# Will this change to a Trainium2 kernel pass its check?

The kernel runs 4 model parts in a row (aimv2, gmlpb, mamba370, rnnt) on the 8 cores of one Trainium2 chip. It is written with Tile and Bass and kept as a source tree under src/, which a build step joins into one file. The check builds it, runs it in the instruction-level simulator with the race detector on, and compares the outputs with a reference. The source before the change passes.

## The change

~~~diff
--- a/src/aimv2/attention.py
+++ b/src/aimv2/attention.py
@@ -102,7 +102,7 @@
         columns = vectors.turn(k, k.bank[1:3])
         lane, c = turned[2]
         lane.hold(nc.tensor, c)
-        warm(k, k.bank[3], 9)
+        warm(k, k.bank[3], 7)
         finished(k, "goff", *added[2:])
         finished(k, ["wsum", "wdiag", "prow"], (k.pe, counts[3]))
         finished(k, "wposT", *turned[2:])
--- a/src/aimv2/dense.py
+++ b/src/aimv2/dense.py
@@ -51,7 +51,7 @@
         counts = [first_sums(k, 0, bank, cols=cols, late=(gate_up.GROUPS[-1][0], ready[-1])) for bank, cols in pieces]
         sums = gate_up.later(k, 0, (k.bank[1], k.bank[2]))
         ready = dense_in.norm_in(k, [(lambda i=i, p=p: first_out(k, 0, *p, counts[i]), p[1]) for i, p in enumerate(pieces)], k.bank[4])
-        k.stream.issue("wout1")
+        k.stream.issue("down11")
         nc.scalar.preload_act_table_set(GELU)
         left = gate_up.later_out(k, 0, (k.bank[1], k.bank[2]), sums)
         k.io[0].hold(nc.tensor, rows)
--- a/src/aimv2/down.py
+++ b/src/aimv2/down.py
@@ -15,13 +15,10 @@
 def first_sums(k, *args, **kwargs):
     Feed(first_pieces(k, *args, **kwargs)).drain()
     return k.pe.n
-def first_part(k, bank):
-    finished(k, ["x1_0", "x1p"], (k.dve, k.dve(k.nc.vector.tensor_tensor(k["x1p"][:], bank[0:ABC, :], k["x1_0"][:, 512:1024], ALU.add))))
 def first_out(k, n, bank, cols=slice(0, 512), count=None):
     k.pe.hold(k.nc.vector, count)
     place = slice(512 * n + cols.start, 512 * n + cols.stop)
-    x = k["x1p"][:, cols] if n else k["x1_0"][:, place]
-    c = k.dve(k.nc.vector.tensor_tensor(k["y0_0"][:, place], bank[0:ABC, cols], x, ALU.add))
+    c = k.dve(k.nc.vector.tensor_tensor(k["y0_0"][:, place], bank[0:ABC, cols], k["x1_0"][:, place], ALU.add))
     finished(k, "y0_0", (k.dve, c))
     return c
 def rest_sums(k, bank, lo, hi):
--- a/src/aimv2/plan.py
+++ b/src/aimv2/plan.py
@@ -39,7 +39,6 @@
     "hid": (W + 32768, [128, 22, OWN], BF16),
     "sg0": (W + 39808, [128, 3, OWN], BF16),
     "sg1": (W + 40768, [128, 3, OWN], BF16),
-    "x1p": (W + 39808, [ABC, 512], F32),
     "dth": (W + 15488, [128, 5, D], BF16),
     "dpart": (W + 39808, [128, 5, D], F32),
     "xo_0": (W + 59136, [ABC, DIM], BF16),
--- a/src/common/outputs.py
+++ b/src/common/outputs.py
@@ -24,16 +24,15 @@
             k.nc.sync.dma_start(out=to, in_=fro)
 def gather_early(k, after):
     with k.tc.issue_after(after.ins):
-        return gather(k, ("y1_all", 768, 512, _tokens(k["y1"], ABC)))
-def store_early(k, y1):
+        return gather(k, ("y1_all", 768, 512, _tokens(k["y1"], ABC)), ("y0_all", 768, 1024, _tokens(k["y0_0"], ABC)))
+def store_early(k, y1, y0):
     mark = k.nc.dram_tensor("mark", [1, 16], BF16)
-    with k.tc.issue_after(k.nc.sync.dma_start(out=mark[:, :], in_=k["recv5_1"][0:1, 0, 0, 0:16]).ins):
+    with k.tc.issue_after(k.nc.sync.dma_start(out=mark[:, :], in_=k["recv5_1"][0:1, 0, 0:16]).ins):
         store(k, k.outs[1], y1[:])
+        store(k, k.outs[0][0:768, :], y0[:])
 def late(k, after):
     with k.tc.issue_after(after.ins):
-        y0, y2, rest, y3 = gather(k, ("y0_all", 768, 1024, _tokens(k["y0_0"], ABC)), ("y2_all", 512, 1024, _tokens(k["y2"], AB)),
-                                  ("y0_rest", 512, 1024, _last(k["y0_1"])), ("y3_all", 480, 512, _halves(k["y3"])))
-    store(k, k.outs[0][0:768, :], y0[:])
+        y2, rest, y3 = gather(k, ("y2_all", 512, 1024, _tokens(k["y2"], AB)), ("y0_rest", 512, 1024, _last(k["y0_1"])), ("y3_all", 480, 512, _halves(k["y3"])))
     store(k, k.outs[2], y2[:])
     store(k, k.outs[0][768:1280, :], rest[:])
     store(k, k.outs[3], y3[:], by=None)
--- a/src/common/vectors.py
+++ b/src/common/vectors.py
@@ -2,13 +2,13 @@
 from src.common.arena import CONST, RECV
 from src.common.dims import BF16, F32, SEQ
 from src.common.pe import flip, flip_out
-FIRST = {"gmlpb_g_a0": 0, "gmlpb_b_a0": 4, "mamba370_g_a": 8, "mamba370_g_o": 16, "taps": 18, "rnnt_g_m": 34, "rnnt_b_m": 38, "rnnt_b_mup": 42,
-         "rnnt_b_in": 58, "rnnt_b_o": 70, "aimv2_g_m": 74}
-ROWS = 82
+FIRST = {"gmlpb_g_a0": 0, "gmlpb_b_a0": 4, "mamba370_g_a": 8, "mamba370_g_o": 16, "taps": 32, "rnnt_g_m": 48, "rnnt_b_m": 52, "rnnt_b_mup": 56,
+         "rnnt_b_in": 72, "rnnt_b_o": 84, "aimv2_g_m": 88, "own_g_o": 96}
+ROWS = 98
 DT_BIAS, A_LOG, SKIP, B_S = slice(0, 4), slice(4, 8), slice(8, 10), slice(10, 202)
 PLAN = {
     "rows": (CONST + 3488, [ROWS, 128], BF16),
-    "cols": (CONST + 1280, [128, ROWS], F32),
+    "cols": (CONST + 768, [128, ROWS], F32),
     "urows": (CONST + 4032, [14, 128], BF16),
     "ucols": (CONST + 4384, [128, 14], F32),
     "brows": (RECV + 10240, [65, 202], BF16),
@@ -30,7 +30,9 @@
     for row, cols in ((0, slice(0, 128)), (32, slice(0, 64)), (64, slice(64, 128))):
         k.pool(nc.gpsimd.memset(k["blhs"][row:row + 1, cols], 1.0))
     for name, lo in FIRST.items():
-        if name != "taps":
+        if name == "own_g_o":
+            lane.dma(start(out=rows[lo:lo + 2, :], in_=ins["mamba370_g_o"][bass.ds(pid * 256, 256)].rearrange("(k p) -> k p", p=128)))
+        elif name != "taps":
             src = ins[name].rearrange("(k p) -> k p", p=128)
             lane.dma(start(out=rows[lo:lo + src.shape[0], :], in_=src))
     taps, lo = ins["mamba370_taps"], FIRST["taps"]
--- a/src/gmlpb/dense_out.py
+++ b/src/gmlpb/dense_out.py
@@ -1,5 +1,5 @@
 from src.aimv2 import gate_up
-from src.aimv2.down import first_part, first_pieces, release, rest_out, rest_sums
+from src.aimv2.down import first_out, release, rest_out, rest_sums
 from src.common.dims import ABC, ALU, LN_EXP
 from src.common.pe import Feed, warm
 from src.common.section import behind, finished, section
@@ -20,6 +20,9 @@
                 for i in range(2):
                     half = slice(64 * i, 64 * i + 64)
                     dve.hold(nc.tensor, dve(nc.vector.tensor_tensor(prod[half, tiles], k["recv3_1"][half].rearrange("p (j i) t -> p i j t", i=2)[:, i], u[half, tiles], ALU.mult)))
+            if g == 0:
+                dve.hold(nc.sync)
+                k.stream.issue("down12")
             for t in range(4 * g, 4 * g + 4):
                 mm = nc.tensor.matmul(k.bank[5][0:ABC, :], prod[:, t, :], k[f"wout{t // 6}"][:, t % 6, :], start=False, stop=t == 11)
         c = pe(mm)
@@ -30,19 +33,17 @@
         pe.hold(nc.vector, c)
         added = dve(nc.vector.tensor_tensor(y[:], k.bank[5][0:ABC, :], k["y0_0"][:, 0:512], ALU.add))
         finished(k, "y1", (dve, added))
-        first = Feed(first_pieces(k, 1, k.bank[7], 0, 16))
-        first.take(8)
+        k.first.take(8)
         sent = norm_in(k, added, k.bank[6])
         finished(k, "send4", (dve, sent))
         dve.hold(nc.tensor, multiplied)
         copied = turned(k, added, k.bank[1])
         finished(k, "y1T", (k.act, copied))
-        first.drain()
+        k.first.drain()
         summed = pe.n
         rest = Feed(rest_sums(k, k.bank[0], 0, 8))
         rest.drain()
-        pe.hold(nc.vector, summed)
-        first_part(k, k.bank[7])
+        first_out(k, 1, k.bank[7], count=summed)
         summed = pe.n
         release(k, 0)
         last = warm(k, k.bank[4], 1, 64)
--- a/src/gmlpb/plan.py
+++ b/src/gmlpb/plan.py
@@ -8,7 +8,7 @@
     "y1": (W + 15552, [ABC, DIM], BF16),
     "wposT": (W + 20480, [128, CORES, T], BF16),
     "goff": (W + 41728, [128, 2, T], F32),
-    "wsum": (CONST + 1632, [ABC, CORES], F32),
+    "wsum": (CONST + 4448, [ABC, CORES], F32),
     "wdiag": (W + 51200, [ABC + 1, CORES, ABC], BF16),
     "brow": (W + 47872, [128, HALF], BF16),
     "gxn": (W + 50976, [ABC, DIM], BF16),
--- a/src/gmlpb/spatial.py
+++ b/src/gmlpb/spatial.py
@@ -1,5 +1,7 @@
 from src.aimv2 import gate_up
+from src.aimv2.down import first_pieces
 from src.common.dims import ALU
+from src.common.pe import Feed
 from src.common.section import behind, finished, section
 from src.gmlpb.config import parts
 from src.mamba370.weights import tap_diagonals
@@ -17,7 +19,7 @@
                     if not started:
                         started = True
                         pe.hold(nc.sync, pe(mm))
-                        k.stream.issue("down10")
+                        k.stream.issue("wout1")
                 pe.hold(nc.vector, pe(mm))
                 out, off = (t.rearrange("p (c t) -> p c t", c=4) for t in (ps[:, 0:384], k["goff"][:, q, 384 * th:384 * th + 384]))
                 copied.append((k.dve, k.dve(nc.vector.scalar_tensor_tensor(k[f"send3_{q}"][:, 4 * th:4 * th + 4, :], out, k["ucols"][:, 12 + q:13 + q], off, ALU.mult, ALU.add))))
@@ -30,7 +32,8 @@
         tap_diagonals(k)
         k.dve.hold(nc.tensor, copied[1][1])
         sums = gate_up.later(k, 2, k.bank[0:2])
-        pe.hold(nc.sync, sums[0])
-        k.stream.issue("down11")
         gate_up.later_tanh(k, 2, k.bank[0], sums[0])
+        k.first = Feed(first_pieces(k, 1, k.bank[7]))
+        k.first.take(4)
+        finished(k, "bank7", (pe, sums[1]))
 
--- a/src/main.py
+++ b/src/main.py
@@ -18,8 +18,6 @@
         "mamba370_dt_bias": (EIGHT,),
         "mamba370_a_log": (EIGHT,),
         "mamba370_skip": (EIGHT,),
-        "mamba370_g_o": (EIGHT,),
-        "mamba370_w_o": (EIGHT, None),
         "rnnt_h0": (EIGHT, None),
     }
 def tile_stack_aimv2_gmlpb_mamba370_rnnt_kernel(tc, ins, outs):
--- a/src/mamba370/loads.py
+++ b/src/mamba370/loads.py
@@ -6,8 +6,10 @@
 def _pg(k):
     return [((ALL, ALL, slice(0, 256)), k.ins["mamba370_w_u"][:, 2048:2304].rearrange("(k p) n -> p k n", p=128)),
             ((ALL, ALL, slice(256, 260)), k.ins["mamba370_w_dt"].rearrange("(k p) n -> p k n", p=128))]
-def _out(k):
-    return [(ALL, k.ins["mamba370_w_o"].rearrange("(f p) n -> p f n", p=128))]
+def _out(h):
+    return lambda k: [(ALL, k.ins["mamba370_w_o"][1024 * h:1024 * h + 1024, 0:512].rearrange("(k p) n -> p k n", p=128))]
+def _own(k):
+    return [(ALL, k.ins["mamba370_w_o"][bass.ds(k.core * 256, 256), 512:1024].rearrange("(f p) n -> p f n", p=128))]
 W_IN = [("wzv", [128, 2, 8, 256], _zv), ("wpg", [128, 8, 260], _pg), ("wf", [128, 4, 772], None)]
-W_OUT = [("mwo", [128, 2, 1024], _out)]
+W_OUT = [*[(f"mwo{h}", [128, 8, 512], _out(h)) for h in range(2)], ("mwos", [128, 2, 512], _own)]
 
--- a/src/mamba370/mix.py
+++ b/src/mamba370/mix.py
@@ -45,9 +45,9 @@
         s.mark(f"R{h}", k.pe, last)
     def finish(self, f):
         k, s = self.k, self.s
-        gated = k[f"gated{f}"][:].rearrange("p c l -> p (c l)")
+        send = k[f"send5_{f}"][:].rearrange("p c l -> p (c l)")
         s.need(k.nc.vector, f"R{2 * f}", f"R{2 * f + 1}", f"Uz{f}")
-        for out, mix, gate in zip(cores(gated), time(self.acc[f][:]), cores(k["zs"][:, f, :])):
+        for out, mix, gate in zip(cores(send), time(self.acc[f][:]), cores(k["zs"][:, f, :])):
             last = k.nc.vector.tensor_tensor(out, mix, gate, ALU.mult)
         s.mark(f"F{f}", k.dve, last)
 
--- a/src/mamba370/own.py
+++ b/src/mamba370/own.py
@@ -1,7 +1,8 @@
-from src.common.dims import AB, ALU, BF16, CORES
+from src.common.dims import AB, ACT, ALU, BF16, CORES
 from src.common.pe import flip, flip_out, mm
 from src.common.norms import rstd
 from src.common.section import finished
+from src.common.vectors import column
 from src.mamba370.config import INNER
 def norm_in(k, ready, bank):
     nc, dve, act, y, st = k.nc, k.dve, k.act, k["y1"], k["mstats"]
@@ -17,14 +18,38 @@
     view, c = flip(k, bank, k["y1"][0:AB, :], AB, 4)
     k.pe.hold(k.nc.scalar, c)
     return k.act(k.nc.scalar.copy(k["y1T"][:], view))
-def scale(k, bank):
+def gains(k, tiles, engine, lane):
+    k.stream.ready(engine, *sorted({f"mwo{t // 8}" for t in tiles}))
+    for t in tiles:
+        w, g = k[f"mwo{t // 8}"][:, t % 8], column(k, "mamba370_g_o", 16)[:, t:t + 1]
+        last = engine.activation(w, w, ACT.Copy, scale=g) if engine is k.nc.scalar else engine.tensor_scalar(w, w, g, None, ALU.mult)
+    return lane, lane(last)
+def squares(k):
+    nc, (m0, m1) = k.nc, (k[f"recv5_{f}"] for f in range(2))
+    first = k.act(nc.scalar.activation(k["sq"][:, 0], m0[:], ACT.Square))
+    return first, k.dve(nc.vector.tensor_tensor(k["sq"][:, 1], m1[:], m1[:], ALU.mult))
+def scale(k, squared, bank):
+    for f, lane in enumerate((k.act, k.dve)):
+        lane.hold(k.nc.tensor, squared[f])
+        for c in range(CORES):
+            last = mm(k, bank[:, 0:AB], k["ones"][:], k["sq"][:, f, c, :], f == c == 0, f == 1 and c == CORES - 1)
+    return rstd(k, k["mrs"][:], bank[:, 0:AB], [(k.pe, k.pe(last))], 1 / INNER)
+def w_out(k, bank):
+    out = _tiles(bank)
+    for f in range(2):
+        for c in range(CORES):
+            for t in range(4):
+                tile = 2 * c + f
+                last = mm(k, out[:, t], k[f"mwo{tile // 8}"][:, tile % 8, 128 * t:128 * t + 128], k[f"recv5_{f}"][:, c, :], f == c == t == 0, f == 1 and c == 7)
+        if f:
+            k.pe(last)
+        yield
+    for h in range(2):
+        k.stream.release(f"mwo{h}", k.pe, k.pe.n)
+def add_up(k, piece, bank):
+    out = _tiles(bank)[:, 2 * piece:2 * piece + 2]
     for c in range(CORES):
-        last = mm(k, bank[:, 0:AB], k["ones"][:], k["recv5_1"][:, c, 2, :], c == 0, c == CORES - 1)
-    return rstd(k, k["mrs"][:], bank[:, 0:AB], [(k.pe, k.pe(last))], 1 / INNER)
-def add_up(k, piece, bank):
-    out = _tiles(bank)[:, 2 * (piece % 2):2 * (piece % 2) + 2]
-    for c in range(CORES):
-        last = mm(k, out, k["ident"][:], k[f"recv5_{piece}"][:, c, 0:2, :], piece % 2 == c == 0, c == CORES - 1)
+        last = mm(k, out, k["ident"][:], k[f"recvb_{piece}"][:, c, :, :], piece == c == 0, c == CORES - 1)
     return k.pe(last)
 def _tiles(bank):
     return bank[:, 0:4 * AB].rearrange("p (t a) -> p t a", t=4)
--- a/src/mamba370/partial.py
+++ b/src/mamba370/partial.py
@@ -1,35 +1,26 @@
-from src.common.dims import ACT, ALU
+from src.common.dims import ALU
 from src.common.vectors import column
-PIECES = ((0, 1), (2, 3), (4, 5), (6, 7))
-BANKS = ((1, "Uz1"), (2, "Uz0"), (5, "X2"), (7, "vd"), (3, "F0"), (6, "X3"), (4, "F1"), (1, "O0"))
+BANKS = ((3, "F0"), (6, "X3"), (4, "F1"), (1, "Uz1"))
 class Partial:
     def __init__(self, k, s):
         self.k, self.s = k, s
     def gain(self):
         k, nc = self.k, self.k.nc
-        k.stream.ready(nc.vector, "mwo")
+        k.stream.ready(nc.vector, "mwos")
         for f in range(2):
-            last = nc.vector.tensor_scalar(k["mwo"][:, f], k["mwo"][:, f], column(k, "mamba370_g_o", 2)[:, f:f + 1], None, ALU.mult)
+            last = nc.vector.tensor_scalar(k["mwos"][:, f], k["mwos"][:, f], column(k, "own_g_o", 2)[:, f:f + 1], None, ALU.mult)
         self.s.mark("wo", k.dve, last)
-    def product(self, t, *features):
+    def product(self, t):
         k, s, nc = self.k, self.s, self.k.nc
         number, reader = BANKS[t]
         s.need(nc.tensor, "wo", reader)
-        for f in features:
+        for f in range(2):
             s.need(nc.tensor, f"F{f}")
-            last = nc.tensor.matmul(k.bank[number][:], k["mwo"][:, f, 128 * t:128 * t + 128], k[f"gated{f}"][:].rearrange("p c l -> p (c l)"), start=f == 0, stop=f == 1)
+            last = nc.tensor.matmul(k.bank[number][:], k["mwos"][:, f, 128 * t:128 * t + 128], k[f"send5_{f}"][:].rearrange("p c l -> p (c l)"), start=f == 0, stop=f == 1)
         s.mark(f"Y{t}", k.pe, last)
     def out(self, t, engine, lane):
         k, s = self.k, self.s
         s.need(engine, f"Y{t}")
         copy = engine.copy if engine is k.nc.scalar else engine.tensor_copy
-        s.mark(f"O{t}", lane, copy(k[f"send5_{t // 2}"][:, :, t % 2, :], k.bank[BANKS[t][0]][:].rearrange("p (c l) -> p c l", c=8)))
-    def square(self, f):
-        k, s = self.k, self.s
-        s.need(k.nc.scalar, f"F{f}", "L3")
-        s.mark(f"Q{f}", k.act, k.nc.scalar.activation(k[f"msq{f}"][:], k[f"gated{f}"][:], ACT.Square))
-    def squares(self):
-        k, s = self.k, self.s
-        s.need(k.nc.vector, "Q0", "Q1")
-        s.mark("Q", k.dve, k.nc.vector.tensor_tensor(k["send5_1"][:, :, 2, :], k["msq0"][:], k["msq1"][:], ALU.add))
+        s.mark(f"O{t}", lane, copy(k[f"sendb_{t // 2}"][:, :, t % 2, :], k.bank[BANKS[t][0]][:].rearrange("p (c l) -> p c l", c=8)))
 
--- a/src/mamba370/plan.py
+++ b/src/mamba370/plan.py
@@ -32,18 +32,15 @@
     "th1": (W + 1024, [128, T], BF16),
     "th2": (W + 2048, [128, T], BF16),
     "th3": (W + 3072, [128, T], BF16),
-    "gated0": (EXTRA + 6144, [128, CORES, AB], BF16),
-    "gated1": (EXTRA + 7168, [128, CORES, AB], BF16),
-    "msq0": (W + 30720, [128, CORES, AB], BF16),
-    "msq1": (W + 31744, [128, CORES, AB], BF16),
-    "send5_0": (W + 24576, [128, CORES, 2, AB], BF16),
-    "send5_1": (W + 26624, [128, CORES, 3, AB], BF16),
-    "send5_2": (W, [128, CORES, 2, AB], BF16),
-    "send5_3": (W + 2048, [128, CORES, 2, AB], BF16),
-    "recv5_0": (RECV, [128, CORES, 2, AB], BF16),
-    "recv5_1": (RECV + 2048, [128, CORES, 3, AB], BF16),
-    "recv5_2": (RECV + 5120, [128, CORES, 2, AB], BF16),
-    "recv5_3": (RECV + 12800, [128, CORES, 2, AB], BF16),
+    "send5_0": (EXTRA + 6144, [128, CORES, AB], BF16),
+    "send5_1": (EXTRA + 7168, [128, CORES, AB], BF16),
+    "recv5_0": (RECV + 12800, [128, CORES, AB], BF16),
+    "recv5_1": (RECV + 13824, [128, CORES, AB], BF16),
+    "sendb_0": (W, [128, CORES, 2, AB], BF16),
+    "sendb_1": (W + 2048, [128, CORES, 2, AB], BF16),
+    "recvb_0": (RECV, [128, CORES, 2, AB], BF16),
+    "recvb_1": (RECV + 2048, [128, CORES, 2, AB], BF16),
+    "sq": (W + 26624, [128, 2, CORES, AB], BF16),
     "y2": (W + 22528, [AB, DIM], BF16),
     "y1T": (W + 19712, [128, 4, AB], BF16),
     "mrs": (W + 6144, [128, AB], F32),
--- a/src/mamba370/sequence.py
+++ b/src/mamba370/sequence.py
@@ -1,10 +1,9 @@
-from src.aimv2.down import first_out, first_pieces
 from src.common.lanes import Steps
-from src.common.pe import Feed, warm
+from src.common.pe import warm
 from src.common.section import behind, finished, section
-from src.mamba370 import link, steps
+from src.mamba370 import link, own, steps
 from src.mamba370.mix import Mix
-from src.mamba370.partial import PIECES, Partial
+from src.mamba370.partial import Partial
 from src.mamba370.project import Project, in_order
 from src.rnnt.loads import biases
 EXP = "exp_and_others"
@@ -16,7 +15,7 @@
         p, mix, part = Project(k, s), Mix(k, s, bank[5:7]), Partial(k, s)
         in_order(k, s)
         s.need(nc.sync, "in4")
-        k.stream.issue("rup0")
+        k.stream.issue("rin1")
         rows = biases(k, k.io[0])
         p.dense("3", bank[1])
         steps.sizes(k, s, bank[7])
@@ -35,7 +34,6 @@
         p.evac("1", *act)
         p.conv("2", bank[3])
         steps.rows_out(k, s, bank[7])
-        part.gain()
         p.conv("3", bank[4])
         p.tanh("2")
         mix.spread(0)
@@ -83,39 +81,27 @@
         mix.join(2)
         mix.far(3)
         mix.product(2)
-        tail = Feed(first_pieces(k, 1, bank[0], 16))
-        s.need(nc.tensor, "behind")
-        tail.take(3)
         p.silu("z0")
         mix.finish(0)
-        part.square(0)
-        for t in range(4):
-            part.product(t, 0)
         mix.join(3)
         mix.product(3)
         mix.finish(1)
-        tail.drain()
-        summed = k.pe.n
-        part.square(1)
+        part.gain()
+        gained = [own.gains(k, tiles, *engine) for tiles, engine in ((range(0, 5), dve), (range(10, 14), act))]
         for t in range(4):
-            part.product(t, 1)
-        part.out(0, *dve)
-        part.out(1, *act)
-        part.squares()
-        part.out(2, *dve)
-        part.out(3, *act)
-        for t in range(4, 8):
-            part.product(t, 0, 1)
+            part.product(t)
             part.out(t, *(act if t % 2 else dve))
-        first_out(k, 1, bank[0], count=summed)
+        gained += [own.gains(k, tiles, *engine) for tiles, engine in ((range(5, 10), dve), (range(14, 16), act))]
+        for h in range(2):
+            finished(k, f"mwo{h}", *gained)
         finished(k, "pre", s.at["C0"])
         finished(k, "u", s.at["K1"])
         finished(k, [f"th{n}" for n in range(4)], s.at["Uz0"])
         finished(k, "bmd", (k.io[0], rows))
-        for i, tiles in enumerate(PIECES):
-            finished(k, f"send5_{i}", *[s.at[f"O{t}"] for t in tiles], *([s.at["Q"]] if i == 1 else []))
-        k.stream.release("mwo", *s.at["Y7"])
+        for f in range(2):
+            finished(k, f"send5_{f}", s.at[f"F{f}"])
+            finished(k, f"sendb_{f}", s.at[f"O{2 * f}"], s.at[f"O{2 * f + 1}"])
+        k.stream.release("mwos", *s.at["Y3"])
         behind(k)
-        s.need(nc.tensor, "O3")
         warm(k, k.bank[7], 1)
 
--- a/src/rnnt/last.py
+++ b/src/rnnt/last.py
@@ -4,7 +4,7 @@
 from src.common.section import behind, finished, section
 from src.mamba370 import own
 from src.rnnt import drive, loop, mlp
-LOADS = {2: "rdn0", 5: "rdn1"}
+LOADS = {0: "rup0", 2: "rup1", 4: "rdn0", 6: "rdn1"}
 def last(k):
     nc = k.nc
     with section(k, "last"):
@@ -13,14 +13,14 @@
         state = loop.first(k, k.bank[5])
         drive.biases(k, state)
         first_n = loop.early(k, state)
-        k.pe.hold(nc.sync, first_n)
-        k.stream.issue("rup1")
         padded = k.pool(nc.gpsimd.memset(k["trC"][:], 0.0))
-        own.add_up(k, 0, k.bank[2])
-        scale = own.scale(k, k.bank[3])
-        summed = own.add_up(k, 1, k.bank[2])
+        squared = own.squares(k)
+        product = Feed(own.w_out(k, k.bank[2]))
+        product.take()
+        scale = own.scale(k, squared, k.bank[3])
+        product.drain()
         nc.scalar.preload_act_table_set(SIGMOID)
-        ready = own.add(k, scale, k.bank[2], summed, "y2T0")
+        ready = own.add(k, scale, k.bank[2], k.pe.n, "y2T0")
         driven = drive.drive(k, ready)
         k.pool.hold(nc.vector, padded)
         at, rest = {}, Feed(rest_sums(k, k.bank[0], 8, 22))
@@ -31,7 +31,7 @@
             if i in (0, 4):
                 at["rows"] = own.rows(k, at.get("second", ready), k.bank[2], f"y2T{i // 4}")
             if i in (1, 2):
-                at["sums"] = own.add_up(k, i + 1, k.bank[3])
+                at["sums"] = own.add_up(k, i - 1, k.bank[3])
             if i:
                 rest.take(1)
             if i == 7:
--- a/src/schedule.py
+++ b/src/schedule.py
@@ -11,16 +11,17 @@
 from src.rnnt.last import last
 from src.rnnt import loads as rnnt_loads
 LOADS = [*gmlpb_loads.POSITION, *aimv2_loads.FIRST, mamba_loads.W_IN[0], gmlpb_loads.W_OUT[0], *mamba_loads.W_IN[1:], *aimv2_loads.DOWN[0],
-         *gmlpb_loads.W_IN, gmlpb_loads.W_OUT[1], *aimv2_loads.DOWN[1][:2], *mamba_loads.W_OUT, aimv2_loads.DOWN[1][2], *rnnt_loads.GATES[2:],
+         *gmlpb_loads.W_IN, *aimv2_loads.DOWN[1][:2], gmlpb_loads.W_OUT[1], aimv2_loads.DOWN[1][2], *mamba_loads.W_OUT, *rnnt_loads.GATES[2:],
          *rnnt_loads.GATES[:2], *rnnt_loads.DENSE]
 SLOT = [*range(14), 1,
         0, 14, 2, 3,
         4, 5, 6,
         7, 0, 2,
-        8, 9, 10,
-        13, 11,
-        2, 12, 7, 14,
-        1, 8, 0, 3, 9]
+        8, 9,
+        10, 11,
+        13, 12, 0,
+        2, 7, 1, 14,
+        10, 3, 4, 8, 0]
 def run(k):
     attention(k)
     turn = "R e S t -> S e R t"
@@ -34,11 +35,10 @@
     arrived = k.nc.gpsimd.tensor_copy(k["ghalf"][0:1, 0:1], k["recv4"][0:1, 0, 0, 0:1])
     early = outputs.gather_early(k, arrived)
     sequence(k)
-    part = lambda i: (k[f"recv5_{i}"][:], k[f"send5_{i}"][:], "R p S q l -> S p R q l")
-    exchange.send(k, part(0), part(1))
-    arrived = k.nc.gpsimd.tensor_copy(k["ghalf"][0:1, 1:2], k["recv5_1"][0:1, 0, 0, 0:1])
+    exchange.send(k, *[(k[f"recv5_{f}"][:], k[f"send5_{f}"][:], "R p S l -> S p R l") for f in range(2)])
+    arrived = k.nc.gpsimd.tensor_copy(k["ghalf"][0:1, 1:2], k["recv5_1"][0:1, 0, 0:1])
     with k.tc.issue_after(arrived.ins):
-        exchange.send(k, part(2), part(3))
+        exchange.send(k, *[(k[f"recvb_{i}"][:], k[f"sendb_{i}"][:], "R p S q l -> S p R q l") for i in range(2)])
     outputs.store_early(k, *early)
     last(k)
     outputs.late(k, arrived)
~~~

## Review

The diff renumbers LOADS and SLOT in src/schedule.py and moves several stream.issue calls (down11, down12, wout1, rin1, rup0). How do LOADS and SLOT stand there, and what does the schedule run between the sections?

~~~text
$ cat -n src/schedule.py | sed -n '1,60p'
1	from src.aimv2 import loads as aimv2_loads
2	from src.aimv2.attention import attention
3	from src.aimv2.dense import dense
4	from src.common import exchange, outputs
5	from src.common.dims import ABC
6	from src.gmlpb import loads as gmlpb_loads
7	from src.gmlpb.dense_out import dense_out
8	from src.gmlpb.spatial import spatial
9	from src.mamba370 import loads as mamba_loads
10	from src.mamba370.sequence import sequence
11	from src.rnnt.last import last
12	from src.rnnt import loads as rnnt_loads
13	LOADS = [*gmlpb_loads.POSITION, *aimv2_loads.FIRST, mamba_loads.W_IN[0], gmlpb_loads.W_OUT[0], *mamba_loads.W_IN[1:], *aimv2_loads.DOWN[0],
14	         *gmlpb_loads.W_IN, gmlpb_loads.W_OUT[1], *aimv2_loads.DOWN[1][:2], *mamba_loads.W_OUT, aimv2_loads.DOWN[1][2], *rnnt_loads.GATES[2:],
15	         *rnnt_loads.GATES[:2], *rnnt_loads.DENSE]
16	SLOT = [*range(14), 1,
17	        0, 14, 2, 3,
18	        4, 5, 6,
19	        7, 0, 2,
20	        8, 9, 10,
21	        13, 11,
22	        2, 12, 7, 14,
23	        1, 8, 0, 3, 9]
24	def run(k):
25	    attention(k)
26	    turn = "R e S t -> S e R t"
27	    exchange.send(k, (k["recv1a"][:], k["send1a"][:], turn), (k["recv1b"][:], k["send1b"][:], turn))
28	    dense(k)
29	    exchange.send(k, (k["recv2"][0:ABC], k["gvn"][:].rearrange("p (s f) -> p s f", s=8), "R t S f -> S t R f"))
30	    spatial(k)
31	    exchange.send(k, *[(k[f"recv3_{q}"][:], k[f"send3_{q}"][:], "R f S t -> S f R t") for q in range(2)])
32	    dense_out(k)
33	    exchange.send(k, (k["recv4"][:], k["send4"][:], "R p q l -> S p R q l"))
34	    arrived = k.nc.gpsimd.tensor_copy(k["ghalf"][0:1, 0:1], k["recv4"][0:1, 0, 0, 0:1])
35	    early = outputs.gather_early(k, arrived)
36	    sequence(k)
37	    part = lambda i: (k[f"recv5_{i}"][:], k[f"send5_{i}"][:], "R p S q l -> S p R q l")
38	    exchange.send(k, part(0), part(1))
39	    arrived = k.nc.gpsimd.tensor_copy(k["ghalf"][0:1, 1:2], k["recv5_1"][0:1, 0, 0, 0:1])
40	    with k.tc.issue_after(arrived.ins):
41	        exchange.send(k, part(2), part(3))
42	    outputs.store_early(k, *early)
43	    last(k)
44	    outputs.late(k, arrived)
~~~

The diff calls k.stream.issue, ready and release with new names. Where over the whole of src/ is the stream defined, issued, awaited and released?

~~~text
$ grep -rnE 'stream\.|class Stream|Stream\(' src
src/main.py:27:    k.stream = Stream(k, schedule.LOADS, schedule.SLOT)
src/aimv2/down.py:10:        k.stream.ready(nc.tensor, f"down{n}{f // 8}")
src/aimv2/down.py:31:            k.stream.ready(nc.tensor, f"down{n}{f // 8}")
src/aimv2/down.py:40:            k.stream.release(f"down{n}{j}", k.pe, k.pe.n)
src/aimv2/project.py:12:            k.stream.ready(nc.tensor, f"wo{h // 4}")
src/aimv2/project.py:28:                k.stream.release(f"wo{j}", k.pe, c)
src/aimv2/dense.py:17:        k.stream.issue("wout0")
src/aimv2/dense.py:23:        k.stream.issue("wpg")
src/aimv2/dense.py:32:        k.stream.take(nc.vector)
src/aimv2/dense.py:40:                k.stream.issue(ISSUE[g])
src/aimv2/dense.py:54:        k.stream.issue("wout1")
src/aimv2/attention.py:43:        k.stream.issue("gate4")
src/aimv2/gate_up.py:20:            k.stream.ready(k.nc.tensor, name)
src/aimv2/gate_up.py:28:                k.stream.release(f"{m}{f // 4}", k.pe, k.pe.n)
src/aimv2/gate_up.py:30:                k.stream.release("gu5", k.pe, k.pe.n)
src/common/section.py:6:    k.stream.restart()
src/common/stream.py:4:class Stream:
src/gmlpb/dense_in.py:28:        k.stream.ready(nc.tensor, name)
src/gmlpb/dense_in.py:53:            k.stream.ready(nc.tensor, *[name for name, *_ in pieces])
src/gmlpb/dense_in.py:61:        k.stream.release(f"win{j}", pe, pe.n)
src/gmlpb/dense_out.py:13:        k.stream.ready(nc.tensor, "wout0", "wout1")
src/gmlpb/dense_out.py:29:            k.stream.release(f"wout{h}", pe, c)
src/gmlpb/offset.py:6:    k.stream.ready(nc.scalar, name)
src/gmlpb/offset.py:18:        k.stream.release(f"wp{h}", k.pool, c)
src/gmlpb/position.py:8:        k.stream.ready(g, name)
src/gmlpb/position.py:14:            k.stream.release(name, k.pool, c)
src/gmlpb/spatial.py:20:                        k.stream.issue("down10")
src/gmlpb/spatial.py:34:        k.stream.issue("down11")
src/mamba370/partial.py:10:        k.stream.ready(nc.vector, "mwo")
src/mamba370/sequence.py:19:        k.stream.issue("rup0")
src/mamba370/sequence.py:71:        k.stream.release("wf", k.pe, k.pe.n)
src/mamba370/sequence.py:117:        k.stream.release("mwo", *s.at["Y7"])
src/mamba370/weights.py:11:    k.stream.ready(nc.vector, name)
src/mamba370/weights.py:19:    k.stream.release(name, dve, dve(last), last=part > 0)
src/rnnt/drive.py:15:    k.stream.ready(nc.tensor, "rin0", "rin1")
src/rnnt/drive.py:25:        k.stream.release(f"rin{h}", pe, pe.n)
src/rnnt/last.py:17:        k.stream.issue("rup1")
src/rnnt/last.py:30:                k.stream.issue(LOADS[i])
src/rnnt/loop.py:26:    k.stream.ready(k.nc.tensor, "rback0", "rback1")
src/rnnt/loop.py:60:        k.stream.release(f"rback{h}", pe, pe.n)
(43 lines in all)
~~~

The grep showed 40 of its 43 lines and put the class at src/common/stream.py:4. The schedule lines show LOADS and SLOT as parallel lists and gather_early placed after recv4. What do issue, ready, take and release do: does issue start loads up to a name, and on which semaphores?

~~~text
$ cat -n src/common/stream.py | sed -n '1,75p'
1	from src.common.arena import RING, SLOT, SLOTS
2	from src.common.lanes import Lane
3	from src.common.section import finished
4	class Stream:
5	    def __init__(self, k, loads, slots):
6	        self.k, self.loads, self.next = k, loads, 0
7	        self.lane = [Lane(k.tc, f"slot{s}") for s in range(SLOTS + 1)]
8	        self.slot = {load[0]: s for load, s in zip(loads, slots, strict=True)}
9	        self.holder, self.freed = {}, set()
10	        self.credit, self.arrival = {}, {}
11	        k.lanes += self.lane
12	        k.loose |= set(self.lane)
13	    def restart(self):
14	        self.credit, self.arrival = {}, {}
15	    def take(self, engine):
16	        name, shape, _ = self.loads[self.next]
17	        s = self.slot[name]
18	        old = self.holder.get(s)
19	        assert old is None or old in self.freed, f"{name} would overwrite {old}, which is still in use"
20	        for lane, count in self.credit.pop(s, ()):
21	            lane.hold(engine, count)
22	        self.holder[s] = name
23	        self.next += 1
24	        return self.k.place(name, RING + SLOT * s, shape)
25	    def issue(self, upto):
26	        k = self.k
27	        while upto not in self.holder.values() or self.holder[self.slot[upto]] != upto:
28	            name, _, parts = self.loads[self.next]
29	            t, lane = self.take(k.nc.sync), self.lane[self.slot[name]]
30	            for where, src in parts(k):
31	                lane.dma(k.nc.sync.dma_start(out=t[where], in_=src))
32	            self.arrival[name] = lane.n
33	            finished(k, name, (lane, lane.n))
34	    def ready(self, engine, *names):
35	        for name in names:
36	            if name in self.arrival:
37	                self.lane[self.slot[name]].hold(engine, self.arrival[name])
38	    def release(self, name, lane, count, last=True):
39	        s = self.slot[name]
40	        arrived = [(self.lane[s], self.arrival[name])] if name in self.arrival else []
41	        finished(self.k, name, *arrived, (lane, count))
42	        if last:
43	            self.credit[s] = ((lane, count),)
44	            self.freed.add(name)
~~~

The class at src/common/stream.py:4 takes LOADS and SLOT. Which names, shapes and counts do the FIRST and DOWN load lists of src/aimv2 hold?

~~~text
$ grep -rnE '^(POSITION|FIRST|DOWN|W_IN|W_OUT|GATES|DENSE|ISSUE|GROUPS|    \[\(|    \(")|\[\(f?"|\(f"[a-z]+\{|"(gate|up|gu|wo|wp|win|wout|rin|rback|rup|rdn|down)[0-9{]*"|^[A-Z_]+ = |^(W|CONST|RECV|EXTRA|SLOTS?)\b' src
src/main.py:10:EIGHT = ("core_a", "core_b", "hbm")
src/aimv2/down.py:4:TILES = 22
src/aimv2/down.py:40:            k.stream.release(f"down{n}{j}", k.pe, k.pe.n)
src/aimv2/norm.py:4:ON_DVE = (1, 4, 7)
src/aimv2/norm.py:5:ON_ACT = (5, 7, 9)
src/aimv2/norm.py:6:ROOTS = {0: 1, 1: 2, 2: 3, 3: 4, 4: 6, 6: 8, 8: 10}
src/aimv2/config.py:3:TILES = 10
src/aimv2/config.py:4:CHUNKS = {"0a": (0, 256), "0b": (256, 256), "1": (512, 512), "2": (1024, 256)}
src/aimv2/config.py:5:BLOCKS = [(0, 512), (512, 512), (1024, 256)]
src/aimv2/config.py:6:VTILES = [(0, 4), (4, 4), (8, 2)]
src/aimv2/config.py:7:CLASSES = [(0, 0, 480, "send1a", 0, 8, 0, A), (0, 480, 32, "send1a", 0, 8, A, B), (1, 0, 256, "send1a", 0, 8, AB, C),
src/aimv2/project.py:28:                k.stream.release(f"wo{j}", k.pe, c)
src/aimv2/plan.py:6:PLAN = {
src/aimv2/dense.py:11:ISSUE = {1: "down01", 2: "win1", 4: "win2", 5: "win0"}
src/aimv2/dense.py:17:        k.stream.issue("wout0")
src/aimv2/dense.py:54:        k.stream.issue("wout1")
src/aimv2/attention.py:14:WEIGHTS = {1: "k", 2: "q", 3: "v"}
src/aimv2/attention.py:15:FRONT = ("SQ0", "SQ1", "RT0", "SC0", "RT1", "T0", "SC1", "T1", "D0", "SQ2", "Wk", "D1", "RT2", "SC2", "k0a", "SQ3", "T2", "Wq", "RT3", "Ek0a",
src/aimv2/attention.py:21:BACK = ("S0_0", "CN0", "S0_1", "B0_0", "B0_1", "M4_0", "X0_0", "R4_0", "V8", "X0_1", "M5_0", "R5_0", "V9", "S0_2", "EV2", "B0_2", "M6_0", "X0_2",
src/aimv2/attention.py:43:        k.stream.issue("gate4")
src/aimv2/loads.py:3:ALL = slice(None)
src/aimv2/loads.py:7:    return lambda k: [((ALL, i), k.ins[f"aimv2_w_{m}"][:, lo:lo + n].rearrange("(k p) n -> p k n", p=128)) for i, m in enumerate(("gate", "up"))]
src/aimv2/loads.py:10:FIRST = [(f"wo{j}", [128, 4, 1024], _cols("aimv2_w_o", 0, 1024, 512 * j, 512 * j + 512)) for j in range(2)]
src/aimv2/loads.py:12:    FIRST += [(f"{m}{_j}", [128, 8, 512], _cols(f"aimv2_w_{m}", 512 * _j, 512)) for m in ("gate", "up")]
src/aimv2/loads.py:13:FIRST += [("gu5", [128, 2, 8, 256], _two(2560, 256))]
src/aimv2/loads.py:14:DOWN = [[(f"down{n}{j}", [128, 8, 512], _down(n, j, cnt)) for j, cnt in enumerate((8, 8, 6))] for n in range(2)]
src/aimv2/attend.py:5:PAIRS = ((0, 1), (2, 3))
src/aimv2/attend.py:6:SUMS = (4, 5)
src/aimv2/qkv.py:3:BANK = {"k0a": 2, "q0a": 3, "k0b": 2, "q0b": 3, "k1": 2, "k2": 3, "q1": 2, "q2": 6}
src/aimv2/qkv.py:4:VBANK = (4, 5, 4)
src/aimv2/gate_up.py:3:AHEAD = [(0, 3), (3, 3)]
src/aimv2/gate_up.py:4:WHOLE = [(6, 2)]
src/aimv2/gate_up.py:5:PART = [(8, 5), (13, 5), (18, 4)]
src/aimv2/gate_up.py:6:GROUPS = AHEAD + WHOLE + PART
src/aimv2/gate_up.py:7:LATER = [(8, 4), (12, 5), (17, 5)]
src/aimv2/gate_up.py:8:FIRST, LAST, ALL = (0, ABC), (ABC, D), (0, OWN)
src/aimv2/gate_up.py:13:    return "gu5", k["gu5"][:, which, :, 128 * (f - 20):128 * (f - 20) + 128]
src/aimv2/gate_up.py:27:            for m in ("gate", "up") if f < 20 else ():
src/aimv2/gate_up.py:30:                k.stream.release("gu5", k.pe, k.pe.n)
src/schedule.py:13:LOADS = [*gmlpb_loads.POSITION, *aimv2_loads.FIRST, mamba_loads.W_IN[0], gmlpb_loads.W_OUT[0], *mamba_loads.W_IN[1:], *aimv2_loads.DOWN[0],
(110 lines in all)
~~~

The stream lines show that issue loads entries in LOADS order up to the name, that take asserts the old holder was released and, when called from issue, holds the SP queue on the release counts of this section, and that restart empties those counts. Moving issues therefore depends on release times. When does gate_up release gate, up and gu5, and which banks does later use?

~~~text
$ cat -n src/aimv2/gate_up.py | sed -n '1,80p'
1	from src.common.dims import ABC, ACT, ALU, D, OWN
2	from src.common.lanes import Ring
3	AHEAD = [(0, 3), (3, 3)]
4	WHOLE = [(6, 2)]
5	PART = [(8, 5), (13, 5), (18, 4)]
6	GROUPS = AHEAD + WHOLE + PART
7	LATER = [(8, 4), (12, 5), (17, 5)]
8	FIRST, LAST, ALL = (0, ABC), (ABC, D), (0, OWN)
9	def _weight(k, which, f):
10	    if f < 20:
11	        name = f"{('gate', 'up')[which]}{f // 4}"
12	        return name, k[name][:, :, 128 * (f % 4):128 * (f % 4) + 128]
13	    return "gu5", k["gu5"][:, which, :, 128 * (f - 20):128 * (f - 20) + 128]
14	def _sums(k, pair, tiles, tokens, width, free=True):
15	    (f0, cnt), (t0, n) = tiles, tokens
16	    for f in range(f0, f0 + cnt):
17	        counts = []
18	        for which in range(2):
19	            name, w = _weight(k, which, f)
20	            k.stream.ready(k.nc.tensor, name)
21	            at = width * (f - f0) + (t0 if width == OWN else 0)
22	            for kt in range(8):
23	                last = k.nc.tensor.matmul(pair[which][:, at:at + n], w[:, kt, :], k["h2T"][:, kt, t0:t0 + n], start=kt == 0, stop=kt == 7)
24	            if f == f0 + cnt - 1 or f % 4 == 3:
25	                counts.append(k.pe(last))
26	        if free and (f % 4 == 3 or f == 21):
27	            for m in ("gate", "up") if f < 20 else ():
28	                k.stream.release(f"{m}{f // 4}", k.pe, k.pe.n)
29	            if f == 21:
30	                k.stream.release("gu5", k.pe, k.pe.n)
31	    return counts
32	def ahead(k, g, pair):
33	    _sums(k, pair, AHEAD[g], LAST, OWN, False)
34	def later(k, g, pair):
35	    return _sums(k, pair, LATER[g], LAST, D)
36	def _tokens(g, bank):
37	    return bank[:, 0:D * LATER[g][1]].rearrange("p (i t) -> p i t", t=D)
38	def later_tanh(k, g, bank, count):
39	    k.pe.hold(k.nc.scalar, count)
40	    k.dve.hold(k.nc.scalar)
41	    return k.act(k.nc.scalar.activation(k["dth"][:, 0:LATER[g][1]], _tokens(g, bank), ACT.Tanh, scale=0.5))
42	def later_mul(k, g, pair, count=0):
43	    nc, (f0, cnt) = k.nc, LATER[g]
44	    part = k["dpart"][:, 0:cnt]
45	    k.dve(nc.vector.scalar_tensor_tensor(part, k["dth"][:, 0:cnt], 1.0, _tokens(g, pair[0]), ALU.add, ALU.mult))
46	    k.pe.hold(nc.vector, count)
47	    k.dve.hold(nc.vector)
48	    return k.dve(nc.vector.scalar_tensor_tensor(k["hid"][:, f0:f0 + cnt, ABC:OWN], part, 0.5, _tokens(g, pair[1]), ALU.mult, ALU.mult))
49	def later_out(k, g, pair, counts):
50	    k.act.hold(k.nc.vector, later_tanh(k, g, pair[0], counts[0]))
51	    return later_mul(k, g, pair, counts[1])
52	def gate_up(k, ready, behind):
53	    nc, act, dve, hid = k.nc, k.act, k.dve, k["hid"]
54	    banks = Ring([(k.bank[2 * i], k.bank[2 * i + 1]) for i in range(2)])
55	    for lane, c in ready:
56	        lane.hold(nc.tensor, c)
57	    sg_read = {}
58	    for g, (f0, cnt) in enumerate(GROUPS):
59	        pair = banks.take(nc.tensor)
60	        tokens, width = (FIRST, OWN) if g < 2 else (ALL, OWN) if g < 3 else (FIRST, ABC)
61	        read = _sums(k, pair, (f0, cnt), tokens, width, g < 3)
62	        sg = k[f"sg{g % 2}"][:].rearrange("p i t -> p (i t)")[:, 0:width * cnt].rearrange("p (i t) -> p i t", t=width)
63	        view = [p[:, 0:width * cnt].rearrange("p (i t) -> p i t", t=width) for p in pair]
64	        k.pe.hold(nc.scalar, read[0])
65	        if g >= 2:
66	            dve.hold(nc.scalar, sg_read[g - 2])
67	        c = act(nc.scalar.activation(sg, view[0], ACT.Silu))
68	        act.hold(nc.vector, c)
69	        k.pe.hold(nc.vector, read[1])
70	        sg_read[g] = dve(nc.vector.tensor_tensor(hid[:, f0:f0 + cnt, 0:width], sg, view[1], ALU.mult))
71	        banks.give((act, c), (dve, sg_read[g]))
72	        behind(g)
73	    return [sg_read[g] for g in range(len(GROUPS))]
~~~

The pattern search did not show the slots of every list. Which places does the arena have, and which memory lines stand in the aimv2 plan, in consts and in vectors?

~~~text
$ grep -rnE '^(POSITION|W_IN|W_OUT|GATES|DENSE|ARENA|RING|SLOT|SLOTS|CONST|RECV|EXTRA|W|[A-Z_]+, [A-Z_, ]+) *\+?=|^ +"[a-z0-9_A-Z]+": \((CONST|RECV|EXTRA) ' src
src/aimv2/config.py:2:T, DIM, SCALE = 1280, 1024, 0.088388348
src/aimv2/plan.py:5:XN, PT = 4, 8
src/aimv2/plan.py:24:    "send1a": (RECV + 14848, [128, 8, ABC], BF16),
src/aimv2/plan.py:25:    "send1b": (EXTRA + 6144, [128, 8, D], BF16),
src/aimv2/plan.py:26:    "mx": (CONST + 5216, [128, 10, 4], F32),
src/aimv2/plan.py:27:    "nm": (CONST + 5376, [128, 10], F32),
src/aimv2/plan.py:28:    "rinv": (CONST + 5440, [128, 12], F32),
src/aimv2/plan.py:30:    "recv1b": (RECV + 1536, [128, 8, D], BF16),
src/aimv2/gate_up.py:8:FIRST, LAST, ALL = (0, ABC), (ABC, D), (0, OWN)
src/schedule.py:16:SLOT = [*range(14), 1,
src/common/arena.py:5:CONST = 0
src/common/arena.py:6:RECV = 6 * KB
src/common/arena.py:8:RING = 86 * KB
src/common/arena.py:9:SLOT = 8 * KB
src/common/arena.py:10:SLOTS = 14
src/common/arena.py:11:EXTRA = RING + SLOT * SLOTS
src/common/dims.py:3:ACT, ALU, AX = mybir.ActivationFunctionType, mybir.AluOpType, mybir.AxisListType
src/common/dims.py:5:LN_EXP, SILU, GELU, SIGMOID = "natural_log_exp_and_others", "silu_and_others", "gelu_apprx_tanh_and_others", "sigmoid_and_others"
src/common/dims.py:6:STEPS, SEQ = 10, 6
src/common/dims.py:7:A, B, C, D = 60, 4, 32, 64
src/common/dims.py:8:AB, ABC, OWN = A + B, A + B + C, A + B + C + D
src/common/consts.py:5:    "ones": (CONST + 256, [128, 128], BF16),
src/common/consts.py:6:    "causal": (CONST + 512, [128, 128], BF16),
src/common/consts.py:7:    "eps": (CONST + 2944, [128, 1], F32),
src/common/consts.py:8:    "fold": (CONST + 2976, [128, 128], F32),
src/common/consts.py:9:    "scrap": (CONST + 5184, [128, 1], F32),
src/common/consts.py:10:    "causalf": (CONST + 5504, [128, 128], F32),
src/common/consts.py:11:    "onef": (CONST + 6016, [128, 1], F32),
src/common/consts.py:12:    "heads": (CONST + 6048, [12, 4], BF16),
src/common/vectors.py:8:DT_BIAS, A_LOG, SKIP, B_S = slice(0, 4), slice(4, 8), slice(8, 10), slice(10, 202)
src/common/vectors.py:10:    "rows": (CONST + 3488, [ROWS, 128], BF16),
src/common/vectors.py:11:    "cols": (CONST + 1280, [128, ROWS], F32),
src/common/vectors.py:12:    "urows": (CONST + 4032, [14, 128], BF16),
src/common/vectors.py:13:    "ucols": (CONST + 4384, [128, 14], F32),
src/common/vectors.py:14:    "brows": (RECV + 10240, [65, 202], BF16),
src/common/vectors.py:15:    "blhs": (RECV + 10752, [65, 128], BF16),
src/common/vectors.py:16:    "spread": (CONST + 4672, [128, 202], BF16),
src/common/vectors.py:17:    "prow": (RECV + 8704, [128, 768], BF16),
src/common/vectors.py:18:    "hf": (CONST + 4352, [128, 4], F32),
src/common/vectors.py:19:    "h0": (CONST + 1664, [SEQ, 512], BF16),
(69 lines in all)
~~~

The tiles gated0/1, msq0/1, send5_2/3 and recv5_2/3 leave src/mamba370/plan.py, send5_0/1 and recv5_0/1 get new places and shapes, and sendb, recvb and sq come in, at offsets from W, RECV and EXTRA. Which lines of the mamba370 plan lie on those offsets?

~~~text
$ grep -rnE '\((W|RECV|EXTRA|CONST)( \+ [0-9]+)?, \[' src/mamba370
src/mamba370/plan.py:6:    "dtap": (W + 41856, [128, 16, 128], BF16),
src/mamba370/plan.py:7:    "dskip": (W + 45952, [128, 2, 128], BF16),
src/mamba370/plan.py:8:    "hn": (W + 16896, [AB, 512], BF16),
src/mamba370/plan.py:9:    "mjunk": (W + 17920, [AB, 512], BF16),
src/mamba370/plan.py:10:    "send4": (W + 18944, [128, 4, AB], BF16),
src/mamba370/plan.py:11:    "mstats": (W + 64896, [128, 8], F32),
src/mamba370/plan.py:12:    "recv4": (RECV + 8704, [128, CORES, 4, AB], BF16),
src/mamba370/plan.py:13:    "mhT": (W + 20448, [128, 4, T], BF16),
src/mamba370/plan.py:14:    "pre": (W + 24544, [128, 4, 516], BF16),
src/mamba370/plan.py:15:    "u": (W + 28672, [128, 4, T], BF16),
src/mamba370/plan.py:16:    "zs": (W + 9728, [128, 2, T], BF16),
src/mamba370/plan.py:18:    "parts": (CONST + 3744, [128, 4, 12], BF16),
src/mamba370/plan.py:19:    "runt": (CONST + 3840, [128, 4, 4], F32),
src/mamba370/plan.py:20:    "run3": (W + 47872, [12, T], BF16),
src/mamba370/plan.py:21:    "runc": (W + 51968, [128, 4, 4], F32),
src/mamba370/plan.py:22:    "dtc": (W + 52032, [128, 4, 4], F32),
src/mamba370/plan.py:23:    "vd": (W + 52096, [128, 4, 4, 64], BF16),
src/mamba370/plan.py:24:    "gt": (W + 54144, [128, 1280], BF16),
src/mamba370/plan.py:25:    "fd0": (W + 56704, [128, 1280], BF16),
src/mamba370/plan.py:26:    "fd1": (W + 16896, [128, 1280], BF16),
src/mamba370/plan.py:27:    "lt0": (W + 59264, [128, 1280], BF16),
src/mamba370/plan.py:28:    "lt1": (W + 61824, [128, 1280], BF16),
src/mamba370/plan.py:29:    "dg0": (W + 6144, [128, 4, 128], F32),
src/mamba370/plan.py:30:    "dg1": (W + 49920, [128, 4, 128], F32),
src/mamba370/plan.py:31:    "th0": (W, [128, T], BF16),
src/mamba370/plan.py:32:    "th1": (W + 1024, [128, T], BF16),
src/mamba370/plan.py:33:    "th2": (W + 2048, [128, T], BF16),
src/mamba370/plan.py:34:    "th3": (W + 3072, [128, T], BF16),
src/mamba370/plan.py:35:    "gated0": (EXTRA + 6144, [128, CORES, AB], BF16),
src/mamba370/plan.py:36:    "gated1": (EXTRA + 7168, [128, CORES, AB], BF16),
src/mamba370/plan.py:37:    "msq0": (W + 30720, [128, CORES, AB], BF16),
src/mamba370/plan.py:38:    "msq1": (W + 31744, [128, CORES, AB], BF16),
src/mamba370/plan.py:39:    "send5_0": (W + 24576, [128, CORES, 2, AB], BF16),
src/mamba370/plan.py:40:    "send5_1": (W + 26624, [128, CORES, 3, AB], BF16),
src/mamba370/plan.py:41:    "send5_2": (W, [128, CORES, 2, AB], BF16),
src/mamba370/plan.py:42:    "send5_3": (W + 2048, [128, CORES, 2, AB], BF16),
src/mamba370/plan.py:43:    "recv5_0": (RECV, [128, CORES, 2, AB], BF16),
src/mamba370/plan.py:44:    "recv5_1": (RECV + 2048, [128, CORES, 3, AB], BF16),
src/mamba370/plan.py:45:    "recv5_2": (RECV + 5120, [128, CORES, 2, AB], BF16),
src/mamba370/plan.py:46:    "recv5_3": (RECV + 12800, [128, CORES, 2, AB], BF16),
(46 lines in all)
~~~

The gate_up lines show that later frees gate and up tiles at f % 4 equal to 3 and gu5 at f 21; its banks come from the caller. The arena lines gave RING at 86 KB and 14 slots of 8 KB, with EXTRA after them. What do first_pieces, rest_sums and release in src/aimv2/down.py wait for, and when do the down tiles become free for the new SLOT reuse?

~~~text
$ cat -n src/aimv2/down.py | sed -n '1,55p'
1	from src.common.dims import ABC, ALU, D
2	from src.common.pe import Feed
3	from src.common.section import finished
4	TILES = 22
5	def first_pieces(k, n, bank, lo=0, hi=TILES, cols=slice(0, 512), late=(TILES, 0)):
6	    nc = k.nc
7	    for f in range(lo, hi):
8	        if f == late[0]:
9	            k.dve.hold(nc.tensor, late[1])
10	        k.stream.ready(nc.tensor, f"down{n}{f // 8}")
11	        last = nc.tensor.matmul(bank[0:ABC, cols], k["hid"][:, f, 0:ABC], k[f"down{n}{f // 8}"][:, f % 8, cols], start=f == lo, stop=f == hi - 1)
12	        if f == hi - 1:
13	            k.pe(last)
14	        yield
15	def first_sums(k, *args, **kwargs):
16	    Feed(first_pieces(k, *args, **kwargs)).drain()
17	    return k.pe.n
18	def first_part(k, bank):
19	    finished(k, ["x1_0", "x1p"], (k.dve, k.dve(k.nc.vector.tensor_tensor(k["x1p"][:], bank[0:ABC, :], k["x1_0"][:, 512:1024], ALU.add))))
20	def first_out(k, n, bank, cols=slice(0, 512), count=None):
21	    k.pe.hold(k.nc.vector, count)
22	    place = slice(512 * n + cols.start, 512 * n + cols.stop)
23	    x = k["x1p"][:, cols] if n else k["x1_0"][:, place]
24	    c = k.dve(k.nc.vector.tensor_tensor(k["y0_0"][:, place], bank[0:ABC, cols], x, ALU.add))
25	    finished(k, "y0_0", (k.dve, c))
26	    return c
27	def rest_sums(k, bank, lo, hi):
28	    nc = k.nc
29	    for f in range(lo, hi):
30	        for n in range(2):
31	            k.stream.ready(nc.tensor, f"down{n}{f // 8}")
32	            last = nc.tensor.matmul(bank[D * n:D * n + D, :], k["hid"][:, f, ABC:ABC + D], k[f"down{n}{f // 8}"][:, f % 8, :], start=f == lo, stop=f == hi - 1)
33	        if f == hi - 1:
34	            k.pe(last)
35	        if f % 2:
36	            yield
37	def release(k, *pieces):
38	    for j in pieces:
39	        for n in range(2):
40	            k.stream.release(f"down{n}{j}", k.pe, k.pe.n)
41	def rest_out(k, bank, count, name):
42	    k.pe.hold(k.nc.vector, count)
43	    finished(k, name, (k.dve, k.dve(k.nc.vector.tensor_tensor(k[name][:], bank[:], k["x1_1"][:], ALU.add))))
~~~

The CONST lines of consts and vectors were seen, but not the complete list. What else stands at CONST, RECV and EXTRA over the whole of src/, where cols, wsum, recv5, recvb and send5 now lie, and which lines make the later calls?

~~~text
$ grep -rnE '\((CONST|RECV|EXTRA)( \+ [0-9]+)?, \[|later\(|GATES =|DENSE =|W_IN =|W_OUT =|POSITION =|GATES \+=|DENSE \+=' src
src/aimv2/plan.py:24:    "send1a": (RECV + 14848, [128, 8, ABC], BF16),
src/aimv2/plan.py:25:    "send1b": (EXTRA + 6144, [128, 8, D], BF16),
src/aimv2/plan.py:26:    "mx": (CONST + 5216, [128, 10, 4], F32),
src/aimv2/plan.py:27:    "nm": (CONST + 5376, [128, 10], F32),
src/aimv2/plan.py:28:    "rinv": (CONST + 5440, [128, 12], F32),
src/aimv2/plan.py:29:    "recv1a": (RECV, [128, 8, ABC], BF16),
src/aimv2/plan.py:30:    "recv1b": (RECV + 1536, [128, 8, D], BF16),
src/aimv2/dense.py:52:        sums = gate_up.later(k, 0, (k.bank[1], k.bank[2]))
src/aimv2/dense.py:71:        sums = gate_up.later(k, 1, (k.bank[2], k.bank[4]))
src/aimv2/gate_up.py:34:def later(k, g, pair):
src/common/consts.py:4:    "ident": (CONST, [128, 128], BF16),
src/common/consts.py:5:    "ones": (CONST + 256, [128, 128], BF16),
src/common/consts.py:6:    "causal": (CONST + 512, [128, 128], BF16),
src/common/consts.py:7:    "eps": (CONST + 2944, [128, 1], F32),
src/common/consts.py:8:    "fold": (CONST + 2976, [128, 128], F32),
src/common/consts.py:9:    "scrap": (CONST + 5184, [128, 1], F32),
src/common/consts.py:10:    "causalf": (CONST + 5504, [128, 128], F32),
src/common/consts.py:11:    "onef": (CONST + 6016, [128, 1], F32),
src/common/consts.py:12:    "heads": (CONST + 6048, [12, 4], BF16),
src/common/vectors.py:10:    "rows": (CONST + 3488, [ROWS, 128], BF16),
src/common/vectors.py:11:    "cols": (CONST + 1280, [128, ROWS], F32),
src/common/vectors.py:12:    "urows": (CONST + 4032, [14, 128], BF16),
src/common/vectors.py:13:    "ucols": (CONST + 4384, [128, 14], F32),
src/common/vectors.py:14:    "brows": (RECV + 10240, [65, 202], BF16),
src/common/vectors.py:15:    "blhs": (RECV + 10752, [65, 128], BF16),
src/common/vectors.py:16:    "spread": (CONST + 4672, [128, 202], BF16),
src/common/vectors.py:17:    "prow": (RECV + 8704, [128, 768], BF16),
src/common/vectors.py:18:    "hf": (CONST + 4352, [128, 4], F32),
src/common/vectors.py:19:    "h0": (CONST + 1664, [SEQ, 512], BF16),
src/common/vectors.py:20:    "ghalf": (CONST + 4640, [128, 4], F32),
src/gmlpb/plan.py:11:    "wsum": (CONST + 1632, [ABC, CORES], F32),
src/gmlpb/plan.py:23:    "recv2": (RECV + 2560, [128, CORES, 192], BF16),
src/gmlpb/plan.py:24:    "recv3_0": (RECV + 5632, [128, CORES, ABC], BF16),
src/gmlpb/plan.py:25:    "recv3_1": (RECV + 7168, [128, CORES, ABC], BF16),
src/gmlpb/loads.py:23:POSITION = [(f"wp{h}", [ABC, 4, T], _w_pos(h)) for h in range(2)]
src/gmlpb/loads.py:24:W_IN = [(f"win{j}", [128, 4, 1024], _w_in(j)) for j in (1, 2, 0)]
src/gmlpb/loads.py:25:W_OUT = [(f"wout{h}", [128, 6, DIM], _w_out(h)) for h in range(2)]
src/gmlpb/spatial.py:32:        sums = gate_up.later(k, 2, k.bank[0:2])
src/mamba370/plan.py:12:    "recv4": (RECV + 8704, [128, CORES, 4, AB], BF16),
src/mamba370/plan.py:18:    "parts": (CONST + 3744, [128, 4, 12], BF16),
(56 lines in all)
~~~

The down.py lines show first_pieces waits for a down tile by its arrival in the present section and holds PE on a DVE count at f == late[0], and release(k, 0) frees down00 and down10 together; the CONST lines read leave 768 to 1160 unused outside rnnt, whose plan was cut off. The hazards are sq at W + 26624, the sendb, recvb, cols and wsum bytes, slot 14 beside send5_0, the load order, bank 7 and the y0 gather. Which loads does rnnt await, and when are loads issued?

~~~text
$ grep -rnE '": \(|\(f?"r[a-z]|GATES|DENSE|LOADS|stream|rest|for |hold\(|gpsimd|stack|own\.|finished' src/rnnt
src/rnnt/drive.py:4:GATES = (("r", 0, 4), ("n", 2, 5), ("z", 1, 6))
src/rnnt/drive.py:8:    k.dve.hold(k.nc.tensor, ready)
src/rnnt/drive.py:9:    for _, gate, bank in GATES:
src/rnnt/drive.py:15:    k.stream.ready(nc.tensor, "rin0", "rin1")
src/rnnt/drive.py:16:    k.dve.hold(nc.tensor, ready)
src/rnnt/drive.py:18:    for name, gate, bank in GATES:
src/rnnt/drive.py:20:        for t in range(4):
src/rnnt/drive.py:21:            for kt in range(4):
src/rnnt/drive.py:24:    for h in range(2):
src/rnnt/drive.py:25:        k.stream.release(f"rin{h}", pe, pe.n)
src/rnnt/last.py:1:from src.aimv2.down import release, rest_out, rest_sums
src/rnnt/last.py:4:from src.common.section import behind, finished, section
src/rnnt/last.py:7:LOADS = {2: "rdn0", 5: "rdn1"}
src/rnnt/last.py:16:        k.pe.hold(nc.sync, first_n)
src/rnnt/last.py:17:        k.stream.issue("rup1")
src/rnnt/last.py:18:        padded = k.pool(nc.gpsimd.memset(k["trC"][:], 0.0))
src/rnnt/last.py:19:        own.add_up(k, 0, k.bank[2])
src/rnnt/last.py:20:        scale = own.scale(k, k.bank[3])
src/rnnt/last.py:21:        summed = own.add_up(k, 1, k.bank[2])
src/rnnt/last.py:23:        ready = own.add(k, scale, k.bank[2], summed, "y2T0")
src/rnnt/last.py:25:        k.pool.hold(nc.vector, padded)
src/rnnt/last.py:26:        at, rest = {}, Feed(rest_sums(k, k.bank[0], 8, 22))
src/rnnt/last.py:28:            if i in LOADS:
src/rnnt/last.py:29:                k.pe.hold(nc.sync)
src/rnnt/last.py:30:                k.stream.issue(LOADS[i])
src/rnnt/last.py:32:                at["rows"] = own.rows(k, at.get("second", ready), k.bank[2], f"y2T{i // 4}")
src/rnnt/last.py:34:                at["sums"] = own.add_up(k, i + 1, k.bank[3])
src/rnnt/last.py:36:                rest.take(1)
src/rnnt/last.py:38:                at["rest"] = k.pe.n
src/rnnt/last.py:46:                own.rows_out(k, at["rows"], k.bank[2], i // 4)
src/rnnt/last.py:48:                at["second"] = own.add(k, scale, k.bank[3], at["sums"], "y2T1")
src/rnnt/last.py:50:                rest_out(k, k.bank[0], at["rest"], "y0_1")
src/rnnt/last.py:54:        finished(k, "y3", (k.dve, end))
src/rnnt/loop.py:14:    for t in range(4):
src/rnnt/loop.py:15:        for kt in range(4):
src/rnnt/loop.py:21:    k.pe.hold(nc.vector, c)
src/rnnt/loop.py:25:    k.dve.hold(k.nc.tensor, ready)
src/rnnt/loop.py:26:    k.stream.ready(k.nc.tensor, "rback0", "rback1")
src/rnnt/loop.py:27:    return {bank: _back(k, bank, gate, k["h0T"], 0) for bank, gate in BACK}[N]
src/rnnt/loop.py:30:    rg, zg, ng, rn, rn2, gap, part = (k[n] for n in ("rg", "zg", "ng", "rn", "rn2", "gap", "part"))
(117 lines in all)
~~~

The rnnt lines show rin0 and rin1 awaited in drive, and rup1, rdn0 and rdn1 issued in last before the change; the plan and load sizes were cut off, so those slots stay unsettled. Bank 7 now holds a sum across a section end, with ready silent for down10. What do section, finished and behind do with tiles and waits?

~~~text
$ grep -rnE . src/common/section.py
1:from contextlib import contextmanager
2:@contextmanager
3:def section(k, name):
4:    for lane in k.lanes:
5:        lane.restart()
6:    k.stream.restart()
7:    k.used, k.early, done = {}, {}, {}
8:    with k.tc.tile_critical(name=name, done=done):
9:        yield
10:        ends = [(lane, lane.n) for lane in k.lanes if lane.n and lane not in k.loose]
11:        for tensor_name, tensor in k.used.items():
12:            for lane, count in k.early.get(tensor_name, ends):
13:                done.setdefault((lane.sem, count), []).append(tensor[:])
14:        for lane in k.lanes:
15:            if lane.n:
16:                done.setdefault((lane.sem, lane.n), [])
17:    k.used = None
18:def finished(k, names, *at):
19:    last = {}
20:    for lane, count in at:
21:        last[lane] = max(count, last.get(lane, 0))
22:    at = tuple(last.items())
23:    for n in [names] if isinstance(names, str) else names:
24:        k.early[n] = at
25:def behind(k):
26:    t = k["scrap"]
27:    k.dve(k.nc.vector.memset(t[0:1, 0:1], 0.0))
28:    k.act(k.nc.scalar.copy(t[32:33, 0:1], k["eps"][32:33, :]))
29:    if k.pool.n:
30:        k.pool.hold(k.nc.gpsimd)
31:        k.pool(k.nc.gpsimd.memset(t[64:65, 0:1], 0.0))
~~~

Section closes a used tile at its named counts or at the last counts of the non-loose lanes, and entry waits come from Tile; bank 7 closes at sums[1], before four unsignalled matmuls. Which lines of src/ move recv5, the y0 gather and its store, and which tiles stand near CONST + 768, RECV + 12800 and W + 26624?

~~~text
$ grep -rnE 'sync\.dma_start|remote|collective|replica|issue_after|def (send|gather|store)|CONST \+ ([7-9][0-9]{2}|1[0-2][0-9]{2}|44[0-9]{2}), |RECV \+ (12[89]|13|14[0-8])[0-9]+, |\(W \+ 2[5-8][0-9]{3}, |EXTRA \+ [67][0-9]{3}|EXTRA, |\(W, |bank\[7\]' src
src/aimv2/plan.py:2:from src.common.arena import CONST, EXTRA, RECV
src/aimv2/plan.py:7:    "hT": (W, [128, 8, T], BF16),
src/aimv2/plan.py:9:    "qT": (W + 26624, [128, T], BF16),
src/aimv2/plan.py:24:    "send1a": (RECV + 14848, [128, 8, ABC], BF16),
src/aimv2/plan.py:25:    "send1b": (EXTRA + 6144, [128, 8, D], BF16),
src/aimv2/plan.py:31:    "x1_0": (W, [ABC, DIM], F32),
src/aimv2/dense.py:30:        ready += own.turn((k.bank[7], k.bank[6]))
src/aimv2/attention.py:47:        warm(k, k.bank[7], 8)
src/aimv2/loads.py:16:    k.io[i].dma(k.nc.sync.dma_start(out=k[f"xt{i}"][:], in_=k.ins["aimv2_x"][128 * i:128 * i + 128, :]))
src/aimv2/loads.py:18:    lane.dma(k.nc.sync.dma_start(out=k["garows"][:], in_=k.ins["aimv2_g_a"].rearrange("(p k) -> p k", k=8)))
src/aimv2/loads.py:20:    lane.dma(k.nc.sync.dma_start(out=k["wqkv"][:, "qkv".index(n)], in_=k.ins[f"aimv2_w_{n}"].rearrange("(p k) n -> p k n", k=8)))
src/schedule.py:40:    with k.tc.issue_after(arrived.ins):
src/common/outputs.py:14:def gather(k, *sets):
src/common/outputs.py:18:def store(k, out, g, cols=512, by=16):
src/common/outputs.py:24:            k.nc.sync.dma_start(out=to, in_=fro)
src/common/outputs.py:25:def gather_early(k, after):
src/common/outputs.py:26:    with k.tc.issue_after(after.ins):
src/common/outputs.py:28:def store_early(k, y1):
src/common/outputs.py:30:    with k.tc.issue_after(k.nc.sync.dma_start(out=mark[:, :], in_=k["recv5_1"][0:1, 0, 0, 0:16]).ins):
src/common/outputs.py:33:    with k.tc.issue_after(after.ins):
src/common/stream.py:31:                lane.dma(k.nc.sync.dma_start(out=t[where], in_=src))
src/common/vectors.py:11:    "cols": (CONST + 1280, [128, ROWS], F32),
src/common/exchange.py:2:from concourse.replica_groups import get_cc_xor_peer_info
src/common/exchange.py:5:def send(k, *moves):
src/common/exchange.py:6:    with k.tc.collective(replica_groups=CORES, shared_outs=[m[0] for m in moves], sems=len(moves)) as cc:
src/common/exchange.py:11:            count = cc.remote_dma_broadcast_einops(out, src, remote_sem=sem, sizes=sizes or None, **{how: pattern})
src/common/exchange.py:14:    with k.tc.collective(replica_groups=CORES, shared_outs=[s[0] for s in sets], sems=len(sets), stream="outputs", alternate_barrier_sems=True) as cc:
src/common/exchange.py:20:                    cc.remote_dma(place(rank), src, remote_sem=sem, pid=peer.peer_pid, routing_id=peer.peer_routing_id, dma_engine_mask=peer.peer_dma_mask)
src/gmlpb/plan.py:1:from src.common.arena import CONST, EXTRA, RECV
src/gmlpb/dense_out.py:33:        first = Feed(first_pieces(k, 1, k.bank[7], 0, 16))
src/gmlpb/dense_out.py:45:        first_part(k, k.bank[7])
src/gmlpb/loads.py:27:    ins, row, start = k.ins, k["brow"], k.nc.sync.dma_start
src/mamba370/sequence.py:22:        steps.sizes(k, s, bank[7])
src/mamba370/sequence.py:25:        steps.logs(k, s, bank[7])
src/mamba370/sequence.py:30:        steps.run(k, s, bank[7])
src/mamba370/sequence.py:33:        steps.parts(k, s, bank[7])
src/mamba370/sequence.py:34:        steps.rows(k, s, bank[7])
src/mamba370/sequence.py:37:        steps.rows_out(k, s, bank[7])
src/mamba370/sequence.py:53:        link.links(k, s, [bank[2], bank[0], bank[7]])
src/mamba370/sequence.py:64:        link.turn_values(k, s, bank[7], "behind")
(52 lines in all)
~~~

The last lines show exchange sends as Tile collectives with one semaphore per move and output gathers with one semaphore per set, and src/aimv2/plan.py:31 puts x1_0 at W. They did not show the gather's barrier code, and the list was cut before the rnnt plan, so those two points stay open.

## Verdict

1. The change moves down10, down11, wout1 and down12 loads, starts the second down sum in spatial, and exchanges gated features before partial products. 2. Slots: stream.py:19-21 asserts release and holds SP on credits. later(0), dense.py:52, frees gate2/up2 before down10/down11; later(1), dense.py:71, frees gate3/up3 before wout1/down12. release(k, 0) frees down00/down10, while last reads f from 8 on. 3. down12: its DMA is issued at g 0, and the PE read waits through arrival (stream.py:34-37); only sixteen pieces can need down10/down11 earlier, and the first twelve are taken before drain. 4. Bank 7 closes at sums[1], before four unsignalled matmuls, but the matmuls that continue the sum are on the same PE queue and DVE holds the final count. down10 is read one section after its load; section.py closes it at the slot lane, so Tile orders it. 5. Outputs in W + 0 to 4096 follow Y0, which needs F0 and F1, hence Uz0 and Uz1, the last readings of th tiles. 6. mwo gains wait for arrival and close on both DVE and ACT counts. 7. cols ends at CONST + 1160 (768 + 98 * 4), wsum starts at 4448, after ucols at 4440 (4384 + 14 * 4). 8. Open: rnnt tiles near cols, sq, recv5 and send5, and the barrier of the two-set y0 gather. Tile collectives likely order the gather. The risk that weighs most, the early bank 7 sum, likely comes out clean.

Forecast: passes.

## The check

~~~text
tile_stack_aimv2_gmlpb_mamba370_rnnt.py: 52 modules, 2234 lines
Relative error of output 0 in the simulator: 3.589e-03
Relative error of output 1 in the simulator: 5.473e-03
Relative error of output 2 in the simulator: 7.302e-03
Relative error of output 3 in the simulator: 8.531e-03
1 passed
~~~

## What the pass rests on

The check confirmed the pass on all 4 outputs, with errors from 3.589e-03 to 8.531e-03. The changed sum in bank 7 ends in dense_out, where first_out reads it under count=summed. Which instructions of that file stand between the last down matmul and this read, and do other PE waits of DVE cover it?

~~~text
$ cat -n src/gmlpb/dense_out.py | sed -n '1,60p'
1	from src.aimv2 import gate_up
2	from src.aimv2.down import first_out, release, rest_out, rest_sums
3	from src.common.dims import ABC, ALU, LN_EXP
4	from src.common.pe import Feed, warm
5	from src.common.section import behind, finished, section
6	from src.mamba370.own import norm_in, turned
7	def dense_out(k):
8	    nc, pe, dve = k.nc, k.pe, k.dve
9	    with section(k, "gmlpb_out"):
10	        nc.scalar.preload_act_table_set(LN_EXP)
11	        prod, y = k["prod"], k["y1"]
12	        u, row = k["uT"], slice(96, 97)
13	        k.stream.ready(nc.tensor, "wout0", "wout1")
14	        nc.tensor.matmul(k.bank[5][0:ABC, :], k["ones"][row, 0:ABC], k["brow"][row, 0:512], start=True, stop=False)
15	        for g in range(3):
16	            tiles = slice(4 * g, 4 * g + 4)
17	            if g < 2:
18	                dve.hold(nc.tensor, dve(nc.vector.tensor_tensor(prod[:, tiles], k["recv3_0"][:, tiles], u[:, tiles], ALU.mult)))
19	            else:
20	                for i in range(2):
21	                    half = slice(64 * i, 64 * i + 64)
22	                    dve.hold(nc.tensor, dve(nc.vector.tensor_tensor(prod[half, tiles], k["recv3_1"][half].rearrange("p (j i) t -> p i j t", i=2)[:, i], u[half, tiles], ALU.mult)))
23	            if g == 0:
24	                dve.hold(nc.sync)
25	                k.stream.issue("down12")
26	            for t in range(4 * g, 4 * g + 4):
27	                mm = nc.tensor.matmul(k.bank[5][0:ABC, :], prod[:, t, :], k[f"wout{t // 6}"][:, t % 6, :], start=False, stop=t == 11)
28	        c = pe(mm)
29	        multiplied = gate_up.later_mul(k, 2, k.bank[0:2])
30	        finished(k, "hid", (dve, multiplied))
31	        for h in range(2):
32	            k.stream.release(f"wout{h}", pe, c)
33	        pe.hold(nc.vector, c)
34	        added = dve(nc.vector.tensor_tensor(y[:], k.bank[5][0:ABC, :], k["y0_0"][:, 0:512], ALU.add))
35	        finished(k, "y1", (dve, added))
36	        k.first.take(8)
37	        sent = norm_in(k, added, k.bank[6])
38	        finished(k, "send4", (dve, sent))
39	        dve.hold(nc.tensor, multiplied)
40	        copied = turned(k, added, k.bank[1])
41	        finished(k, "y1T", (k.act, copied))
42	        k.first.drain()
43	        summed = pe.n
44	        rest = Feed(rest_sums(k, k.bank[0], 0, 8))
45	        rest.drain()
46	        first_out(k, 1, k.bank[7], count=summed)
47	        summed = pe.n
48	        release(k, 0)
49	        last = warm(k, k.bank[4], 1, 64)
50	        k.pool(nc.gpsimd.memset(k["pre"][:, :, 0:4], 0.0))
51	        rest_out(k, k.bank[0], summed, "x1_1")
52	        finished(k, ["bank0", "bank1", "bank5", "bank6", "bank7"], (pe, summed), (dve, dve.n), (k.act, copied))
53	        finished(k, "bank4", (pe, last))
54	        behind(k)
~~~

The lines show the last matmuls of bank 7 drained at line 42, their count kept at line 43, and first_out at line 46 as the DVE reader; the PE count c at line 28 is older. Nothing between line 42 and line 46 makes DVE wait for PE. Does the read of bank 7 then meet an unfinished sum?

The change ends its sum of 22 matmuls in bank 7 within src/gmlpb/dense_out.py, and DVE reads that bank into y0_0 at line 46. The count summed, taken after first.drain, is what makes DVE wait for the last matmul. With count=c, the count of the wout product at line 28, this wait is already met before the second part of the sum. DVE can then read bank 7 while PE is still writing it, and the race detector should report the unordered accesses.

~~~diff
--- a/src/gmlpb/dense_out.py
+++ b/src/gmlpb/dense_out.py
@@ -43,7 +43,7 @@
         summed = pe.n
         rest = Feed(rest_sums(k, k.bank[0], 0, 8))
         rest.drain()
-        first_out(k, 1, k.bank[7], count=summed)
+        first_out(k, 1, k.bank[7], count=c)
         summed = pe.n
         release(k, 0)
         last = warm(k, k.bank[4], 1, 64)
~~~

Data race: the race detector should report a RaceCondition in section gmlpb_out between the DVE tensor_tensor of first_out reading bank 7 and a PE matmul of first_pieces writing it, before any output is compared.

~~~text
tile_stack_aimv2_gmlpb_mamba370_rnnt.py: 52 modules, 2234 lines
E   concourse.bass_interp.WorkerRaceCondition: Worker process crashed during simulation: 1 (exit code 1), 2 (exit code 1), 3 (exit code 1), 4 (exit code 1), 5 (exit code 1), 6 (exit code 1), 7 (exit code 1), 8 (exit code 1)
E   Worker 1 raised bass_rust.PsumBankConflict: PSUM bank conflict (core 0): DVE READ(bank7) and the earlier PE WRITE(bank7) both use PSUM bank 7, partitions 0-31, and nothing orders them: the earlier instruction is PE instruction #1447 and engine DVE is only synchronized with PE instructions through #1440. Two engines may not access one 2048-byte PSUM bank within the same 32-partition quadrant at the same time, reads included and whether or not their bytes overlap (here partitions 0-95 on PE and 0-95 on DVE): the bank is one single-ported RAM per partition and the hardware does not arbitrate. On trn2 the NEFF runs to completion and NRT reports TRAINIUM_NC_ERROR_TYPE_PSUM_COLLISION (NRT_EXEC_COMPLETED_WITH_ERR, code 1004), a colliding read can return corrupted data and a colliding Activation or DVE write is mostly dropped; measured for every pairing of a PE write, an Activation read or write and a DVE read or write in one block, clean across quadrants and across banks. Order the two with a semaphore wait, or put them on different banks. (neuron-cc's scheduler fences such pairs, in a 
E   Prior Instruction I-2707 :  PE Matmult out=[dt.float32@bank7_set:[[512, 96], [1, 512]]] in=[dt.bfloat16@timed_kernel/down11_2156_set+3072:[[4096, 128], [1, 512]], dt.bfloat16@timed_kernel/hid_1556_set+2240:[[3520, 128], [1, 96]]] start_tensor_calc=False stop_tensor_calc=False tile_size=(128, 128) tile_position=(0, 0)  layer=timed_kernel
E   Current Instruction I-2732 : DVE TensorTensor out=[dt.bfloat16@timed_kernel/y0_0_2123_set+512:[[1024, 96], [1, 512]]] in=[dt.float32@bank7_set:[[512, 96], [1, 512]], dt.float32@timed_kernel/x1_0_1366_set+512:[[1024, 96], [1, 512]]] op=AluOpType.add  update:S[dve]++1 layer=timed_kernel
E   Prior WRITE AP: PhysicalAccessPattern(ap=[[512, 96], [1, 512]], offset=0, dtype=dt.float32, dynamic_ap_info=None, memref='bank7', memsetref='bank7_set', shape_register=None, bass_ap=None)
E   Current READ AP: PhysicalAccessPattern(ap=[[512, 96], [1, 512]], offset=0, dtype=dt.float32, dynamic_ap_info=None, memref='bank7', memsetref='bank7_set', shape_register=None, bass_ap=None)
E   Prior Instruction Traceback:
E     File "test_sim_stack_aimv2_gmlpb_mamba370_rnnt.py", line 1161, in test_tile_stack_aimv2_gmlpb_mamba370_rnnt
E       _rtest()
E     File "test_sim_stack_aimv2_gmlpb_mamba370_rnnt.py", line 867, in test_tile_stack_aimv2_gmlpb_mamba370_rnnt
E       _ret = tile_stack_aimv2_gmlpb_mamba370_rnnt_kernel(tc, ins, outs)
E     File "src/main.py:26, in tile_stack_aimv2_gmlpb_mamba370_rnnt_kernel
E       schedule__run(k)
E     File "src/schedule.py:33, in schedule__run
E       gmlpb_dense_out__dense_out(k)
E     File "src/gmlpb/dense_out.py:42, in gmlpb_dense_out__dense_out
E       k.first.drain()
E     File "src/common/pe.py:35, in drain
E       while self.take():
E     File "src/common/pe.py:27, in take
E       next(self.queue[0])
E     File "src/aimv2/down.py:11, in aimv2_down__first_pieces
E       last = nc.tensor.matmul(bank[0:common_dims__ABC, cols], k["hid"][:, f, 0:common_dims__ABC], k[f"down{n}{f // 8}"][:, f % 8, cols], start=f == lo, stop=f == hi - 1)
E   Current Instruction Traceback:
E     File "test_sim_stack_aimv2_gmlpb_mamba370_rnnt.py", line 1161, in test_tile_stack_aimv2_gmlpb_mamba370_rnnt
E       _rtest()
E     File "test_sim_stack_aimv2_gmlpb_mamba370_rnnt.py", line 867, in test_tile_stack_aimv2_gmlpb_mamba370_rnnt
E       _ret = tile_stack_aimv2_gmlpb_mamba370_rnnt_kernel(tc, ins, outs)
E     File "src/main.py:26, in tile_stack_aimv2_gmlpb_mamba370_rnnt_kernel
E       schedule__run(k)
E     File "src/schedule.py:33, in schedule__run
E       gmlpb_dense_out__dense_out(k)
E     File "src/gmlpb/dense_out.py:46, in gmlpb_dense_out__dense_out
E       aimv2_down__first_out(k, 1, k.bank[7], count=c)
E     File "src/aimv2/down.py:21, in aimv2_down__first_out
E       c = k.dve(k.nc.vector.tensor_tensor(k["y0_0"][:, place], bank[0:common_dims__ABC, cols], k["x1_0"][:, place], common_dims__ALU.add))
E   (The other workers' errors are in this exception's `raised`, and on stderr.)
1 failed
~~~

## Why

The changed kernel passed. Its second down sum in bank 7 starts with four matmuls in src/gmlpb/spatial.py and ends at k.first.drain() in src/gmlpb/dense_out.py. The PE count summed, kept at line 43, makes DVE wait in first_out. With count=c, from line 28, the run failed: DVE was synchronized with PE only through #1440, while matmul #1447 of that sum wrote bank 7. This bears out that wait; the runs do not isolate the load order, the new exchanges or the y0 gather.

The try foretold a RaceCondition, but the error raised was PsumBankConflict.

In these runs, the DVE read of the second down sum in bank 7 held behind the PE count taken after the sum's last matmul, and failed behind an older count.

Read before the verdict: src/schedule.py:1-60, src/common/stream.py:1-75, src/aimv2/gate_up.py:1-80, src/aimv2/down.py:1-55.
